# Will this change to a Trainium2 kernel pass its check?

The kernel runs 3 model parts in a row (gemma, jetmoe, whisper) on the 8 cores of one Trainium2 chip. It is written with Tile and Bass and kept as a source tree under src/, which a build step joins into one file. The check builds it, runs it in the instruction-level simulator with the race detector on, and compares the outputs with a reference. The source before the change passes.

## The change

~~~diff
--- a/src/common/plan.py
+++ b/src/common/plan.py
@@ -60,6 +60,7 @@
     "keep": _at(_GEMMA, "wd", 16384, 2048),
     "temp": _at(_GEMMA, "wd", 18432, 3584),
     "junk": _at(_GEMMA, "hid", 0, 4096),
+    "late_junk": _at(_GEMMA, "h2", 13824, 4096),
     "hs": _at(_GEMMA, "part0", 2048, 1408),
     "send": _at(_GEMMA, "work", 0, 8192),
     "dense_a": _at(_GEMMA, "hid", 0, 11264),
--- a/src/gemma/down.py
+++ b/src/gemma/down.py
@@ -2,7 +2,7 @@
 from src.common.handover import store_on_root
 from src.common.matmul import accumulate, copy, scaled_sum
 from src.common.norms import square_sum
-from src.common.types import ACT, ALU, DVE, N_CORES, P, ts
+from src.common.types import ACT, ALU, DVE, N_CORES, P, SP, ts
 from src.gemma.config import COLS, D, NF, ROOT_D
 from src.gemma.oproj import scale
 CHUNKS = [slice(at, min(at + 512, D)) for at in range(0, D, 512)]
@@ -29,5 +29,5 @@
     k.ex_out.everyone(k.out_all[t][:], own, **slots(1)).wait()
 def store(k, t):
     rows = k.out[P * t : P * t + P, :]
-    store_on_root(k, {ACT: [(rows, k.out_all[t][:].rearrange("p r c -> p (r c)"))]})
+    store_on_root(k, {SP: [(rows, k.out_all[t][:].rearrange("p r c -> p (r c)"))]})
 
--- a/src/jetmoe/config.py
+++ b/src/jetmoe/config.py
@@ -32,7 +32,7 @@
 RING = 11
 LATE = 5
 UP_START = 10
-HEAD = 4
+HEAD = 3
 GROUPS = ((0, 6), (6, 6), (12, 2), (14, 2))
 N_GROUPS = len(GROUPS)
 DOWN_BANKS = ((0, 3), (3, 3), (6, 3), (9, 3), (12, 2), (14, 2))
--- a/src/jetmoe/dispatch.py
+++ b/src/jetmoe/dispatch.py
@@ -13,12 +13,15 @@
 def turned_blocks(k, tokens):
     main = [k.x_main[:, tokens, n // 2, n % 2, :] for n in range(N_MAIN)]
     return main + [k.x_rest[:, tokens, j, :] for j in range(ND - N_MAIN)]
-def sum_squares(k, b):
-    square_sum(k.nc, k.x[b], k.ssq[:, b : b + 1], k.junk[:])
+def sum_squares(k, b, region="junk"):
+    junk = k.map.tile(region, f"junk{len(k.junk)}", [P, D])
+    k.junk.append(junk)
+    square_sum(k.nc, k.x[b], k.ssq[:, b : b + 1], junk[:])
+    k.map.free(region)
 def norm_scale(k, b):
-    ssq = k.ssq[:, b : b + 1]
-    k.nc.vector.tensor_scalar(ssq, ssq, 1.0 / D, EPS, ALU.mult, ALU.add)
-    rsqrt(k, k.rstd[:, b : b + 1], ssq)
+    col = slice(b, b + 1)
+    k.nc.vector.tensor_scalar(k.mean[:, col], k.ssq[:, col], 1.0 / D, EPS, ALU.mult, ALU.add)
+    rsqrt(k, k.rstd[:, col], k.mean[:, col])
 def x_blocks(k, b):
     return k.x[b].rearrange("p (q j) -> p j q", j=ND)
 def gather_place(k, j):
@@ -44,10 +47,10 @@
         )
 def take_slot_scales(k):
     return copy(k.nc, DVE, k.slot_rstd[:], slot_scales_place(k))
-def evacuate_gathered(k):
+def evacuate_gathered(k, numbers):
     banks = k.bank[k.map.banks("gathered") :]
-    for n, first in enumerate(range(0, ND, PER_BANK)):
-        js = slice(first, min(first + PER_BANK, ND))
+    for n in numbers:
+        js = slice(PER_BANK * n, min(PER_BANK * (n + 1), ND))
         src = SUMS.of_bank(banks[n], js.stop - js.start)
         if n % 2 == 0:
             gains = k.gT[:, js].rearrange("p (j s) -> p j s", s=1).to_broadcast(src.shape)
--- a/src/jetmoe/loads.py
+++ b/src/jetmoe/loads.py
@@ -1,7 +1,7 @@
 import concourse.bass as bass
 from src.common.registers import by_core
 from src.common.stream import Load, by_partition, by_tile, whole
-from src.common.types import ACT, N_CORES, P, ts
+from src.common.types import ACT, N_CORES, P, SP, ts
 from src.jetmoe.config import COLS, D, DOWN, MAIN, ND, N_MAIN, N_PIECES, OWN, PIECE, QOWN, TB
 def load_gates(k):
     loads = [whole(k.gates, by_tile(k.ins["gates"])), whole(k.gT16, by_partition(k.ins["g_m"]))]
@@ -37,8 +37,8 @@
 def load_ring(k, first, end, after=None):
     k.stream.section(f"ring{first}", [k.ring.feed(first, k.pieces[first:end])], after=after)
 def keep_own_rows(k, b):
-    for _, rank in k.net.topology.arms(ACT):
-        k.nc.scalar.dma_start(out=k.sx[OWN + b : P : TB, :], in_=k.x[b][ts(rank, QOWN), :])
+    for _, rank in k.net.topology.arms(SP):
+        k.nc.sync.dma_start(out=k.sx[OWN + b : P : TB, :], in_=k.x[b][ts(rank, QOWN), :])
 def weight_pieces(ins):
     pieces = []
     for name in ("w_gate", "w_up"):
--- a/src/jetmoe/order.py
+++ b/src/jetmoe/order.py
@@ -57,8 +57,6 @@
     k.warm = Warm(k, make_zeros(k, "zeros"), lambda bank: k.bank[bank])
 def take_tile(k, b):
     gather_tile(k, b)
-    if b == TB - 1:
-        evacuate_gathered(k)
     sum_squares(k, b)
     keep_own_rows(k, b)
 def scale_tile(k, b):
@@ -70,20 +68,25 @@
     meanwhile()
     run(steps)
     shared_activate(k, b)
+FALL_BACK = "fall_back"
 def last_tile(k):
     for earlier in range(TB - 1):
         slot_scales(k, earlier)
-    registers(k)
     last_bank(k)
     k.tc.mark_branch_hint_location(FALL_BACK, "LikelyTaken", [PE, DVE, POOL])
-    take_tile(k, TB - 1)
+    gather_tile(k, TB - 1)
+    keep_own_rows(k, TB - 1)
+def last_scale(k):
+    sum_squares(k, TB - 1, "late_junk")
     scale_tile(k, TB - 1)
-    k.map.free("junk")
-FALL_BACK = "fall_back"
 def fall_back(k):
     with k.tc.If(k.overflows > 0, label=FALL_BACK):
+        last_scale(k)
         dense(k)
 def projections(k, *hand_over):
+    evacuate_gathered(k, (0, 1, 2, 4))
+    last_scale(k)
+    evacuate_gathered(k, (3, 5))
     place_experts(k)
     k.p = Pipeline(k)
     open_exchange(k, *hand_over)
--- a/src/jetmoe/plan.py
+++ b/src/jetmoe/plan.py
@@ -33,7 +33,7 @@
     k.groups = m.tile("early", "groups", [P, N_CORES + 1])
     k.limit = m.tile("early", "limit", [N_CORES + 1, 1], F32)
     k.flag = m.tile("early", "flag", [1, 1], I32)
-    k.ssq = m.tile("early", "ssq", [P, TB], F32)
+    k.ssq, k.mean = (m.tile("early", name, [P, TB], F32) for name in ("ssq", "mean"))
     k.rstd = m.tile("early", "rstd", [P, TB], F32)
     k.x_send = [(m.tile("early", f"x_send{i}", [P, 2, P]), m.tile("early", f"xr_send{i}", [16, 2, P])) for i in range(2)]
 def place_ring(k):
@@ -52,7 +52,7 @@
     k.hs = [m.tile("hs", f"hs{b}", [P, FSL]) for b in range(TB)]
     k.rs_wide = [m.tile("rows" if b == TB - 1 else "keep", f"rs_wide{b}", [P, 2, P]) for b in range(TB)]
     k.rs_parts = [m.tile("temp", name, [P, TB]) for name in ("rs_hi", "rs_lo")]
-    k.junk = m.tile("junk", "junk", [P, D])
+    k.junk = []
     k.bank = [m.bank("all", [P, 512], turn=i) for i in range(N_BANKS - 1)]
 def last_bank(k):
     k.bank.append(k.map.bank("all", [P, 512], turn=N_BANKS - 1))
--- a/src/jetmoe/routed.py
+++ b/src/jetmoe/routed.py
@@ -47,22 +47,19 @@
     return [(j, f) for b in range(banks) for j in range(HEAD) for f in range(PER_BANK * b, min(PER_BANK * (b + 1), NF))]
 UP_STARTED = -(-UP_START * NF // BLOCKS_PER_PIECE)
 def gate_projection(k, p):
-    cut, rows, wait = 6 * PER_BANK, HEAD + 2, k.nc.tensor.wait_ge
-    order = head(6) + [(j, f) for j in range(HEAD, rows) for f in range(cut)]
+    cut, rows, wait = 6 * PER_BANK, HEAD + 1, k.nc.tensor.wait_ge
+    order = head(6) + [(HEAD, f) for f in range(cut)]
     for fs in (range(cut, NF - 1), (NF - 1,)):
         order += [(j, f) for j in range(rows) for f in fs]
     order += [(j, f) for j in range(rows, ND) for f in range(NF)]
-    def last_tile():
+    def turn_all():
         slot_scales(k, TB - 1)
-        for _ in shared_products(k, TB - 1):
-            pass
-        k.last_shared.then_inc(p.tile3, 1)
-    def turn_all():
         wait(p.tile3, 3)
         shared_turn(k).then_inc(p.tile3, 1)
-    Projection(k, p, 0).run(
-        order, {(HEAD, 0): last_tile, (0, cut): turn_all, (0, NF - 1): lambda: wait(p.tile3, 5)}
-    )
+    for _ in shared_products(k, TB - 1):
+        pass
+    k.last_shared.then_inc(p.tile3, 1)
+    Projection(k, p, 0).run(order, {(HEAD, 0): turn_all, (0, NF - 1): lambda: wait(p.tile3, 5)})
 def up_projection_rest(k, p):
     for b in range(TB):
         j = UP_START + b
@@ -104,9 +101,9 @@
         k.shape_reg = nc.tensor.shape_register(0)
         nc.tensor.move_shape([k.shape_reg], [[(1, k.n_slots)]])
         gate_projection(k, p)
-        step(nc.vector, [(p.tile3, 1)], lambda: take_slot_scales(k), p.slots)
         shared_activate(k, TB - 1, p.tile3)
         step(nc.scalar, [(p.tile3, 4)], lambda: take_turned(k), p.tile3)
+        step(nc.vector, [(p.tile3, 4)], lambda: take_slot_scales(k), p.slots)
         activate_gate(k, p)
 def up_start_section(k, p):
     wait = k.nc.tensor.wait_ge
--- a/src/schedule.py
+++ b/src/schedule.py
@@ -12,7 +12,7 @@
 from src.jetmoe.loads import load_gates
 from src.jetmoe.order import (
     begin_ring, begin_start, end, fall_back, feed, finish_batch, first_part, fourth_part, last_tile, projections, rows,
-    scale_tile, second_part, share_tile, start_rows, take_tile, third_part,
+    registers, scale_tile, second_part, share_tile, start_rows, take_tile, third_part,
 )
 from src.jetmoe.plan import place_gates, place_x as place_x_jetmoe
 from src.whisper.config import D as D_WHISPER
@@ -58,6 +58,7 @@
     hand_on(2)
     scale_tile(j, 1)
     sum_parts(g, 3)
+    registers(j)
     share_tile(j, 1, lambda: share(g, 3, "z"))
     take_tile(j, 2)
     output_columns(g, 3)
@@ -65,10 +66,10 @@
     share_tile(j, 2, lambda: hand_on(3))
     feed(j, 10, g.ex_out.last_send)
     last_tile(j)
+    for t in range(NT):
+        store_gemma(g, t)
     end_gemma(g)
 def jetmoe(g, j, w):
-    for t in range(NT):
-        store_gemma(g, t)
     g.map.free("rows")
     fall_back(j)
     j.map.free("keep", "temp")
~~~

## Review

The diff moves the square sum and scale of the last tile from last_tile into projections and fall_back, and moves registers before share_tile(j, 1). This look at src/jetmoe/order.py, named in the diff, is to find out what surrounds those calls: in which order does last_tile make them, and what does registers touch there?

~~~text
$ cat -n src/jetmoe/order.py | sed -n '1,80p'
1	from src.common.order import Warm, make_zeros, run
2	from src.common.registers import by_core
3	from src.common.types import AF, DVE, N_CORES, PE, POOL
4	from src.jetmoe.combine import collect, owned_positions, owned_products, send_rows, sum_batch, weigh_rows, weigh_turn
5	from src.jetmoe.config import BATCHES, MAIN, RING, TB
6	from src.jetmoe.dispatch import (
7	    evacuate_gathered, gather_tile, norm_scale, slot_scales, slot_scales_prepare, sum_squares,
8	)
9	from src.jetmoe.down import down_section, down_start_section
10	from src.jetmoe.loads import keep_own_rows, load_own_gates, load_ring, load_shared, weight_pieces
11	from src.jetmoe.overflow import dense, load_flag, overflow_counts, overflow_flag, overflow_limits
12	from src.jetmoe.plan import (
13	    add_slots, last_bank, open_exchange, place_early, place_experts, place_ring, place_routed, place_send, place_start,
14	)
15	from src.jetmoe.route import (
16	    count_routed, load_slots_in_use, load_window_starts, make_tables, number_slots, owner_totals, pick_mine,
17	    window_starts,
18	)
19	from src.jetmoe.routed import Pipeline, gate_section, up_section, up_start_section
20	from src.jetmoe.shared import shared_activate, shared_gather, shared_products, shared_rows_exchange
21	def begin_ring(k):
22	    k.pieces, k.fed = weight_pieces(k.ins), 0
23	    place_ring(k)
24	def feed(k, end, after=None):
25	    add_slots(k, min(end, RING))
26	    load_ring(k, k.fed, end, after)
27	    k.fed = end
28	def first_part(k):
29	    place_early(k)
30	    load_shared(k)
31	    load_own_gates(k)
32	    rest = by_core(k, PE, k.nc.tensor, {"rest_at": lambda r: MAIN if r < N_CORES - 1 else 0})
33	    k.rest_at = rest["rest_at"]
34	    k.nc.scalar.preload_act_table(AF.Silu)
35	    make_tables(k)
36	    overflow_limits(k)
37	    count_routed(k)
38	def second_part(k):
39	    number_slots(k)
40	    pick_mine(k)
41	    owner_totals(k)
42	def third_part(k):
43	    window_starts(k)
44	    owned_products(k)
45	    overflow_counts(k)
46	    owned_positions(k)
47	    weigh_rows(k)
48	def fourth_part(k):
49	    overflow_flag(k)
50	    weigh_turn(k)
51	def registers(k):
52	    load_slots_in_use(k)
53	    load_flag(k)
54	    k.map.free("route")
55	def begin_start(k):
56	    place_start(k)
57	    k.warm = Warm(k, make_zeros(k, "zeros"), lambda bank: k.bank[bank])
58	def take_tile(k, b):
59	    gather_tile(k, b)
60	    if b == TB - 1:
61	        evacuate_gathered(k)
62	    sum_squares(k, b)
63	    keep_own_rows(k, b)
64	def scale_tile(k, b):
65	    norm_scale(k, b)
66	    slot_scales_prepare(k, b)
67	def share_tile(k, b, meanwhile=lambda: None):
68	    steps = shared_products(k, b)
69	    run(steps, 1)
70	    meanwhile()
71	    run(steps)
72	    shared_activate(k, b)
73	def last_tile(k):
74	    for earlier in range(TB - 1):
75	        slot_scales(k, earlier)
76	    registers(k)
77	    last_bank(k)
78	    k.tc.mark_branch_hint_location(FALL_BACK, "LikelyTaken", [PE, DVE, POOL])
79	    take_tile(k, TB - 1)
80	    scale_tile(k, TB - 1)
~~~

The order in src/jetmoe/order.py lines 1 to 80 shows registers frees "route" at line 54 and take_tile evacuated the gathered banks before the square sum at lines 60 to 62; fall_back and projections start after line 80. This look follows evacuate_gathered, slot_scales and slot_scales_prepare: which banks, tiles and orders do they use in src/jetmoe/dispatch.py?

~~~text
$ cat -n src/jetmoe/dispatch.py | sed -n '1,70p'
1	import concourse.bass as bass
2	from src.common.handover import Turned
3	from src.common.matmul import copy, evacuate_scaled
4	from src.common.norms import rsqrt, square_sum
5	from src.common.spread import split
6	from src.common.types import ACT, ALU, DVE, P
7	from src.jetmoe.config import CAP, COLS, D, EPS, MAIN, ND, N_MAIN, PER_BANK, STRIDE, SUMS, TB
8	def input_columns(k, block, t, own):
9	    for tile in k.x_send[t % 2]:
10	        block.release(tile)
11	    sources = [lambda j: own[:, j:MAIN:2], lambda j: own[:, bass.ds(k.rest_at + j, (COLS - MAIN) // 2, 2)]]
12	    Turned(k, block, k.g_own, "outT", t).send(sources, k.x_send[t % 2], (k.x_main[:, t], k.x_rest[:, t]))
13	def turned_blocks(k, tokens):
14	    main = [k.x_main[:, tokens, n // 2, n % 2, :] for n in range(N_MAIN)]
15	    return main + [k.x_rest[:, tokens, j, :] for j in range(ND - N_MAIN)]
16	def sum_squares(k, b):
17	    square_sum(k.nc, k.x[b], k.ssq[:, b : b + 1], k.junk[:])
18	def norm_scale(k, b):
19	    ssq = k.ssq[:, b : b + 1]
20	    k.nc.vector.tensor_scalar(ssq, ssq, 1.0 / D, EPS, ALU.mult, ALU.add)
21	    rsqrt(k, k.rstd[:, b : b + 1], ssq)
22	def x_blocks(k, b):
23	    return k.x[b].rearrange("p (q j) -> p j q", j=ND)
24	def gather_place(k, j):
25	    return SUMS.one(k.bank[k.map.banks("gathered") :], j)
26	def gather_tile(k, b):
27	    for j in range(ND):
28	        k.nc.tensor.matmul(
29	            gather_place(k, j), x_blocks(k, b)[:, j, :], k.pick[:, b, :],
30	            start=b == 0 and j % PER_BANK == 0, stop=b == TB - 1, skip_group_check=True,
31	        )
32	def slot_scales_prepare(k, b):
33	    parts = [part[:, b : b + 1] for part in k.rs_parts]
34	    split(k.nc, *parts, k.rstd[:, b : b + 1])
35	    for n, part in enumerate(parts):
36	        copy(k.nc, DVE, k.rs_wide[b][:, n], part.to_broadcast([P, P]))
37	def slot_scales_place(k):
38	    return k.bank[6][:, 2 * STRIDE : 2 * STRIDE + CAP]
39	def slot_scales(k, b):
40	    out = slot_scales_place(k)
41	    for n in range(2):
42	        k.nc.tensor.matmul(
43	            out, k.rs_wide[b][:, n], k.pick[:, b, :], start=False, stop=(b, n) == (TB - 1, 1), skip_group_check=True
44	        )
45	def take_slot_scales(k):
46	    return copy(k.nc, DVE, k.slot_rstd[:], slot_scales_place(k))
47	def evacuate_gathered(k):
48	    banks = k.bank[k.map.banks("gathered") :]
49	    for n, first in enumerate(range(0, ND, PER_BANK)):
50	        js = slice(first, min(first + PER_BANK, ND))
51	        src = SUMS.of_bank(banks[n], js.stop - js.start)
52	        if n % 2 == 0:
53	            gains = k.gT[:, js].rearrange("p (j s) -> p j s", s=1).to_broadcast(src.shape)
54	            k.nc.vector.tensor_tensor(k.hT[:, js, :], src, gains, ALU.mult)
55	        else:
56	            moves = [(k.hT[:, j, :], gather_place(k, j), j) for j in range(js.start, js.stop)]
57	            evacuate_scaled(k.nc, ACT, moves, k.gT)
~~~

The printed part of src/jetmoe/order.py ends at line 80, inside last_tile, and the diff puts the moved square sum into fall_back and projections below it. This look is to find out the remaining order there: what runs between fall_back, place_experts, the Pipeline and the sections, and what does it free?

~~~text
$ cat -n src/jetmoe/order.py | sed -n '80,140p'
80	    scale_tile(k, TB - 1)
81	    k.map.free("junk")
82	FALL_BACK = "fall_back"
83	def fall_back(k):
84	    with k.tc.If(k.overflows > 0, label=FALL_BACK):
85	        dense(k)
86	def projections(k, *hand_over):
87	    place_experts(k)
88	    k.p = Pipeline(k)
89	    open_exchange(k, *hand_over)
90	    gate_section(k, k.p)
91	    arrivals = shared_gather(k)
92	    up_start_section(k, k.p)
93	    load_window_starts(k)
94	    for arrival in arrivals:
95	        arrival.wait()
96	    place_routed(k)
97	    up_section(k, k.p)
98	    k.map.free("sg", "hs_all", "hs")
99	    place_send(k)
100	def start_rows(k):
101	    down_start_section(k, k.p)
102	def rows(k):
103	    down_section(k, k.p)
104	    k.map.free(*(f"slot{i}" for i in range(RING)), "routed")
105	    shared_rows_exchange(k)
106	    k.arrivals = [send_rows(k, i) for i in range(len(BATCHES))]
107	def finish_batch(k, i, hand_on):
108	    sum_batch(k, i, k.arrivals[i])
109	    hand_on(k, i)
110	    collect(k, i)
111	def end(k):
112	    k.ex.settle()
113	    k.map.free("rows", "early", "send", "arrive")
~~~

Lines 32 to 46 of src/jetmoe/dispatch.py show slot scales accumulating in bank 6, and line 80 to 99 of src/jetmoe/order.py show gate_section right after open_exchange. From gate_projection and HEAD in the diff, this look is to find out which banks the head writes, what tile3 counts, and who waits in src/jetmoe/routed.py.

~~~text
$ cat -n src/jetmoe/routed.py | sed -n '1,80p'
1	from src.common.ring import Blocks, Signals
2	from src.common.steps import critical, step
3	from src.common.types import AF, ALU, P
4	from src.jetmoe.config import (
5	    BLOCKS_PER_PIECE, CAP, HEAD, ND, NF, N_BANKS, N_GROUPS, N_PIECES, PER_BANK, SUMS, TB, UP_START,
6	)
7	from src.jetmoe.dispatch import slot_scales, take_slot_scales
8	from src.jetmoe.shared import (
9	    shared_activate, shared_down_products, shared_products, shared_turn, take_shared_rows, take_turned,
10	)
11	class Pipeline:
12	    def __init__(self, k):
13	        for name in ("started", "descending", "tile3", "slots", "scaled", "gated", "weighed", "upped", "filled", "summed", "taken", "sent"):
14	            setattr(self, name, k.sems.one(name))
15	        for name in ("full", "cut", "turned", "rows"):
16	            setattr(self, name, k.sems.many(name, N_GROUPS))
17	        self.freed = k.ring.freed
18	        self.signal = Signals()
19	def slots_matmul(k, out, lhsT, rhs, first, **how):
20	    if first:
21	        return k.nc.tensor.matmul(out, lhsT, rhs, skip_group_check=True, **how)
22	    reg = k.shape_reg
23	    return k.nc.tensor.matmul(
24	        out.shape_from_register(reg), lhsT, rhs.shape_from_register(reg), skip_group_check=True, **how
25	    )
26	class Projection:
27	    def __init__(self, k, p, phase):
28	        self.k, self.p, self.phase = k, p, phase
29	        self.blocks = Blocks(k.ring, k.nc.tensor, phase * N_PIECES, N_PIECES, BLOCKS_PER_PIECE)
30	    def run(self, order, before=()):
31	        k, p, phase = self.k, self.p, self.phase
32	        before = dict(before)
33	        for j, f in order:
34	            w = self.blocks.at(j * NF + f, P)
35	            before.pop((j, f), lambda: None)()
36	            b, slot = divmod(f, PER_BANK)
37	            mm = slots_matmul(
38	                k, SUMS.one(k.bank, f), w, k.hT[:, j, :],
39	                first=j == 0, start=j == 0 and slot == 0, stop=j == ND - 1,
40	            )
41	            sems = [p.started] if (phase, j, f) == (1, 0, 0) else []
42	            if j == ND - 1 and (slot == PER_BANK - 1 or f == NF - 1):
43	                sems.append(p.filled)
44	            p.signal(mm, *sems, *self.blocks.used(j * NF + f))
45	        assert not before
46	def head(banks):
47	    return [(j, f) for b in range(banks) for j in range(HEAD) for f in range(PER_BANK * b, min(PER_BANK * (b + 1), NF))]
48	UP_STARTED = -(-UP_START * NF // BLOCKS_PER_PIECE)
49	def gate_projection(k, p):
50	    cut, rows, wait = 6 * PER_BANK, HEAD + 2, k.nc.tensor.wait_ge
51	    order = head(6) + [(j, f) for j in range(HEAD, rows) for f in range(cut)]
52	    for fs in (range(cut, NF - 1), (NF - 1,)):
53	        order += [(j, f) for j in range(rows) for f in fs]
54	    order += [(j, f) for j in range(rows, ND) for f in range(NF)]
55	    def last_tile():
56	        slot_scales(k, TB - 1)
57	        for _ in shared_products(k, TB - 1):
58	            pass
59	        k.last_shared.then_inc(p.tile3, 1)
60	    def turn_all():
61	        wait(p.tile3, 3)
62	        shared_turn(k).then_inc(p.tile3, 1)
63	    Projection(k, p, 0).run(
64	        order, {(HEAD, 0): last_tile, (0, cut): turn_all, (0, NF - 1): lambda: wait(p.tile3, 5)}
65	    )
66	def up_projection_rest(k, p):
67	    for b in range(TB):
68	        j = UP_START + b
69	        p.up.run([(j, f) for f in range(NF - 1)])
70	        if b:
71	            k.nc.tensor.wait_ge(p.sent, b)
72	        p.up.run([(j, NF - 1)])
73	        shared_down_products(k, p, b)
74	    j = UP_START + TB
75	    p.up.run([(j, f) for f in range(NF)], {(j, NF - 1): lambda: k.nc.tensor.wait_ge(p.sent, TB)})
76	    p.up.run([(j, f) for j in range(UP_START + TB + 1, ND) for f in range(NF)])
77	def gate_banks():
78	    for b in range(N_BANKS):
79	        yield b, slice(PER_BANK * b, min(PER_BANK * (b + 1), NF))
80	def slot_scale(k, n):
~~~

Line 7 of src/jetmoe/dispatch.py imports PER_BANK, STRIDE, SUMS, CAP and ND from the configuration, and the diff changes HEAD there. This look at src/jetmoe/config.py is to find out the values, and with them which block shares bank 6 with the slot scales.

~~~text
$ cat -n src/jetmoe/config.py | sed -n '1,60p'
1	from src.common.matmul import Accumulators
2	from src.common.plan import BANKS
3	from src.common.types import EIGHT, N_CORES, P
4	T = 512
5	TB = T // P
6	D = 2048
7	ND = D // P
8	COLS = 288
9	MAIN = 256
10	N_MAIN = 2 * (D // COLS)
11	E = 8
12	F = 2816
13	NF = F // P
14	FS = 1408
15	FSL = FS // N_CORES
16	FSA, FSB = P, FSL - P
17	FSJ = FSL // 16
18	DSL = D // N_CORES
19	OWN = T // N_CORES
20	QOWN = OWN // TB
21	EPS = 1e-5
22	CAP = 168
23	WIN = 32
24	STRIDE = 170
25	PER_BANK = 3
26	SUMS = Accumulators(PER_BANK, CAP, STRIDE)
27	N_BANKS = 8
28	UNIT = 2048
29	PIECE = 2 * UNIT
30	N_PIECES = ND * F // PIECE
31	BLOCKS_PER_PIECE = PIECE // P
32	RING = 11
33	LATE = 5
34	UP_START = 10
35	HEAD = 4
36	GROUPS = ((0, 6), (6, 6), (12, 2), (14, 2))
37	N_GROUPS = len(GROUPS)
38	DOWN_BANKS = ((0, 3), (3, 3), (6, 3), (9, 3), (12, 2), (14, 2))
39	CUT_BANKS, TURN_BANKS, SUM_BANKS = (BANKS["jetmoe"][name] for name in ("cut", "turned", "sums"))
40	BATCHES = ((0,), (1,), (2, 3))
41	IN_SBUF = (2, 4, 8)
42	DOWN = (
43	    [(r, 2, 0, 16) for r in range(0, 10, 2)]
44	    + [(r, 4, 0, 6) for r in range(10, 22, 4)]
45	    + [(10, 3, 6, 10), (13, 3, 6, 10)]
46	    + [(16, 3, 6, 6), (19, 3, 6, 6)]
47	    + [(16, 3, 12, 4), (19, 2, 12, 4), (21, 1, 12, 4)]
48	)
49	COMPLETE = (7, 11, 14, 14)
50	SEND_BEHIND = 2 * N_PIECES + COMPLETE[1]
51	def input_shard_spec():
52	    return {
53	        "w_gate": (EIGHT, None, None),
54	        "w_up": (EIGHT, None, None),
55	        "w_down": (EIGHT, None, None),
56	        "w_sg": (None, EIGHT),
57	        "w_su": (None, EIGHT),
58	        "w_sd": (None, EIGHT),
59	    }
60	def batch_columns(i):
~~~

The diff moves the take_slot_scales step in the gate section after take_turned, with its wait changed from tile3 at 1 to tile3 at 4. This look is to find out the rest of the section in src/jetmoe/routed.py: what stands ahead of each step on its engine, and where is the slots semaphore waited for?

~~~text
$ cat -n src/jetmoe/routed.py | sed -n '80,150p'
80	def slot_scale(k, n):
81	    return k.slot_rstd[:].rearrange("p (f s) -> p f s", f=1).to_broadcast([P, n, CAP])
82	def activate_gate(k, p):
83	    nc, mult = k.nc, ALU.mult
84	    for b, fs in gate_banks():
85	        n = fs.stop - fs.start
86	        src, sg, scale = SUMS.of_bank(k.bank[b], n), k.sg[:, fs, :], slot_scale(k, n)
87	        waits = [(p.slots, 1), (p.filled, b + 1)]
88	        step(nc.vector, waits, lambda: nc.vector.tensor_tensor(sg, src, scale, mult), p.scaled)
89	        step(nc.scalar, [(p.scaled, b + 1)], lambda: nc.scalar.activation(sg, sg, AF.Silu), p.gated)
90	    for b, fs in gate_banks():
91	        sg, scale = k.sg[:, fs, :], slot_scale(k, fs.stop - fs.start)
92	        step(nc.vector, [(p.gated, b + 1)], lambda: nc.vector.tensor_tensor(sg, sg, scale, mult), p.weighed)
93	def multiply_up(k, p):
94	    for b, fs in gate_banks():
95	        src, dst, sg = SUMS.of_bank(k.bank[b], fs.stop - fs.start), k.hid[:, fs, :], k.sg[:, fs, :]
96	        waits = [(p.weighed, b + 1), (p.filled, N_BANKS + b + 1)]
97	        step(k.nc.vector, waits, lambda: k.nc.vector.tensor_tensor(dst, src, sg, ALU.mult), p.upped)
98	def gate_section(k, p):
99	    nc = k.nc
100	    slots = k.ring.holding(0, N_PIECES)
101	    used = [k.hsT, *k.hs, k.sg_shared, k.rstd, k.const.ident, k.sg, k.hT, k.slot_rstd, *k.bank]
102	    used += [k.rs_wide[-1], k.pick, k.ws, k.x_main, k.x_rest]
103	    with critical(k, "gate", {(p.tile3, 5): used + slots}):
104	        k.shape_reg = nc.tensor.shape_register(0)
105	        nc.tensor.move_shape([k.shape_reg], [[(1, k.n_slots)]])
106	        gate_projection(k, p)
107	        step(nc.vector, [(p.tile3, 1)], lambda: take_slot_scales(k), p.slots)
108	        shared_activate(k, TB - 1, p.tile3)
109	        step(nc.scalar, [(p.tile3, 4)], lambda: take_turned(k), p.tile3)
110	        activate_gate(k, p)
111	def up_start_section(k, p):
112	    wait = k.nc.tensor.wait_ge
113	    freed = {(0, PER_BANK * b): lambda b=b: wait(p.scaled, b + 1) for b in range(N_BANKS)}
114	    slots = k.ring.holding(N_PIECES, N_PIECES + UP_STARTED)
115	    with critical(k, "up_start", {(p.started, 1): [k.hT, *k.bank, *slots]}):
116	        p.up = Projection(k, p, 1)
117	        p.up.run(head(N_BANKS) + [(j, f) for j in range(HEAD, UP_START) for f in range(NF)], freed)
118	def up_section(k, p):
119	    slots = k.ring.holding(N_PIECES + UP_STARTED - 1, 2 * N_PIECES)
120	    done = {
121	        (p.sent, TB): [k.s_send, k.hs_all, k.wsd],
122	        (p.summed, TB): [k.hid, k.warm.zeros, *k.bank, *slots],
123	        (p.upped, N_BANKS): [k.sg, k.hT],
124	    }
125	    with critical(k, "up", done):
126	        up_projection_rest(k, p)
127	        take_shared_rows(k, p)
128	        multiply_up(k, p)
~~~

NF 22 and PER_BANK 3 (config lines 13 and 25) with routed.py lines 36 to 38 put block 18 at bank 6 slot 0, and slot_scales_place is bank 6 slot 2. The hazards are block (0, 20) overwriting slot scales unread, the tile3 counts, the late_junk bytes, the rows placement, the store queue and the registers order. For the first two: where are tile3 and p.slots raised?

~~~text
$ grep -rnE 'tile3|p\.slots|\.slots\b|last_shared|slot_rstd|late_junk|slot_scales_place|"junk"|\.rstd\b|BANKS = |"gathered"|overflows|"rows"|"h2"|n_slots\b' src
src/jetmoe/dispatch.py:21:    rsqrt(k, k.rstd[:, b : b + 1], ssq)
src/jetmoe/dispatch.py:25:    return SUMS.one(k.bank[k.map.banks("gathered") :], j)
src/jetmoe/dispatch.py:34:    split(k.nc, *parts, k.rstd[:, b : b + 1])
src/jetmoe/dispatch.py:37:def slot_scales_place(k):
src/jetmoe/dispatch.py:40:    out = slot_scales_place(k)
src/jetmoe/dispatch.py:46:    return copy(k.nc, DVE, k.slot_rstd[:], slot_scales_place(k))
src/jetmoe/dispatch.py:48:    banks = k.bank[k.map.banks("gathered") :]
src/jetmoe/config.py:27:N_BANKS = 8
src/jetmoe/config.py:38:DOWN_BANKS = ((0, 3), (3, 3), (6, 3), (9, 3), (12, 2), (14, 2))
src/jetmoe/config.py:39:CUT_BANKS, TURN_BANKS, SUM_BANKS = (BANKS["jetmoe"][name] for name in ("cut", "turned", "sums"))
src/jetmoe/overflow.py:32:    (k.overflows,) = load_values(k, k.flag[0:1, 0:1], [PE, DVE, ACT, POOL, SP], 0, 1, "counts are not negative")
src/jetmoe/overflow.py:44:        diagonal(k, scratch, k.rstd[:, b : b + 1])
src/jetmoe/route.py:72:    (k.n_slots,) = load_values(k, k.starts[0:1, E : E + 1], [PE], 16, CAP, CLAMPED)
src/jetmoe/shared.py:14:    k.last_shared = accumulate(k.nc, out, pairs[half:], first=False)
src/jetmoe/shared.py:17:    rs, sg, hs = k.rstd[:, b : b + 1], k.sg_shared, k.hs[b]
src/jetmoe/order.py:81:    k.map.free("junk")
src/jetmoe/order.py:84:    with k.tc.If(k.overflows > 0, label=FALL_BACK):
src/jetmoe/order.py:113:    k.map.free("rows", "early", "send", "arrive")
src/jetmoe/plan.py:37:    k.rstd = m.tile("early", "rstd", [P, TB], F32)
src/jetmoe/plan.py:42:    for n in range(len(k.ring.slots), end):
src/jetmoe/plan.py:43:        k.ring.slots.append(k.map.tile(f"slot{n}", f"slot{n}", [P, PIECE]))
src/jetmoe/plan.py:46:    k.sx = m.tile("rows", "sx", [P, D])
src/jetmoe/plan.py:47:    k.hT = m.tile("rows", "hT", [P, ND, CAP])
src/jetmoe/plan.py:48:    k.hsT = m.tile("rows", "hsT", [P, 2, T])
src/jetmoe/plan.py:49:    k.s_send = m.tile("rows", "s_send", [P, TB, DSL])
src/jetmoe/plan.py:50:    k.slot_rstd = m.tile("rows", "slot_rstd", [P, CAP], F32)
src/jetmoe/plan.py:51:    k.sg_shared = m.tile("rows", "sg_shared", [P, FSL], F32)
src/jetmoe/plan.py:53:    k.rs_wide = [m.tile("rows" if b == TB - 1 else "keep", f"rs_wide{b}", [P, 2, P]) for b in range(TB)]
src/jetmoe/plan.py:55:    k.junk = m.tile("junk", "junk", [P, D])
src/jetmoe/routed.py:13:        for name in ("started", "descending", "tile3", "slots", "scaled", "gated", "weighed", "upped", "filled", "summed", "taken", "sent"):
src/jetmoe/routed.py:15:        for name in ("full", "cut", "turned", "rows"):
src/jetmoe/routed.py:59:        k.last_shared.then_inc(p.tile3, 1)
src/jetmoe/routed.py:61:        wait(p.tile3, 3)
src/jetmoe/routed.py:62:        shared_turn(k).then_inc(p.tile3, 1)
src/jetmoe/routed.py:64:        order, {(HEAD, 0): last_tile, (0, cut): turn_all, (0, NF - 1): lambda: wait(p.tile3, 5)}
src/jetmoe/routed.py:81:    return k.slot_rstd[:].rearrange("p (f s) -> p f s", f=1).to_broadcast([P, n, CAP])
src/jetmoe/routed.py:87:        waits = [(p.slots, 1), (p.filled, b + 1)]
src/jetmoe/routed.py:101:    used = [k.hsT, *k.hs, k.sg_shared, k.rstd, k.const.ident, k.sg, k.hT, k.slot_rstd, *k.bank]
src/jetmoe/routed.py:103:    with critical(k, "gate", {(p.tile3, 5): used + slots}):
src/jetmoe/routed.py:105:        nc.tensor.move_shape([k.shape_reg], [[(1, k.n_slots)]])
(70 lines in all)
~~~

Line 101 to 110 of src/jetmoe/routed.py call shared_activate with tile3 and take_turned, imported from src/jetmoe/shared.py at line 8. This look at that file is to find out on which engines tile3 is raised and waited for there.

~~~text
$ cat -n src/jetmoe/shared.py | sed -n '1,75p'
1	from src.common.matmul import accumulate, copy, turn
2	from src.common.steps import step
3	from src.common.types import ACT, AF, ALU, BF16, N_CORES, P, ts
4	from src.jetmoe.config import DSL, FSA, FSB, FSJ, FSL, OWN, TB
5	from src.jetmoe.dispatch import turned_blocks
6	def shared_bank(k, b):
7	    return k.bank[k.map.banks("shared")[b]]
8	def shared_products(k, b):
9	    out = shared_bank(k, b)[:, 0 : 2 * FSL].rearrange("p (n f) -> p n f", n=2)
10	    pairs = [(x, k.ws[:, :, n, :]) for n, x in enumerate(turned_blocks(k, b))]
11	    half = len(pairs) // 2
12	    accumulate(k.nc, out, pairs[:half], last=False)
13	    yield
14	    k.last_shared = accumulate(k.nc, out, pairs[half:], first=False)
15	def shared_activate(k, b, sem=None):
16	    nc, bank = k.nc, shared_bank(k, b)
17	    rs, sg, hs = k.rstd[:, b : b + 1], k.sg_shared, k.hs[b]
18	    def by_block(ap):
19	        return ap.rearrange("p (i j) -> p j i", j=FSJ)
20	    def activate():
21	        return nc.scalar.activation(sg[:], bank[:, 0:FSL], AF.Silu, scale=rs)
22	    def multiply():
23	        out, up = hs[:].rearrange("p (j i) -> p j i", j=FSJ), by_block(bank[:, FSL : 2 * FSL])
24	        return nc.vector.scalar_tensor_tensor(out, up, rs, by_block(sg[:]), ALU.mult, ALU.mult)
25	    step(nc.scalar, [(sem, 1)] if sem else [], activate, sem)
26	    step(nc.vector, [(sem, 2)] if sem else [], multiply, sem)
27	def turned_places(k):
28	    bank = k.bank[k.map.banks("shared_turned")][:].bitcast(BF16).rearrange("p (a b q) -> p a b q", a=2, b=TB)
29	    return bank[:, 0], bank[0:FSB, 1]
30	def shared_turn(k):
31	    for place, f in zip(turned_places(k), (slice(0, FSA), slice(FSA, FSL))):
32	        last = turn(k.nc, k.const.ident, [(place[:, b, :], hs[:, f]) for b, hs in enumerate(k.hs)])
33	    return last
34	def take_turned(k):
35	    for a, (place, rows) in enumerate(zip(turned_places(k), (FSA, FSB))):
36	        last = copy(k.nc, ACT, k.hsT[0:rows, a, :].rearrange("p (b q) -> p b q", b=TB), place)
37	    return last
38	def shared_gather(k):
39	    nj = P // 16
40	    return [
41	        k.ex.everyone(
42	            k.hs_all[:, js, :], src, tracked=True, repeat="R (j i) f -> S (R i) j f", sizes={"j": js.stop - js.start}
43	        )
44	        for src, js in ((k.hsT[:, 0, :], slice(0, nj)), (k.hsT[0:FSB, 1, :], slice(nj, FSJ)))
45	    ]
46	def shared_down_place(k):
47	    return k.bank[k.map.banks("shared_rows")][:, 512 - DSL : 512]
48	def shared_down_products(k, p, b):
49	    for j in range(FSJ):
50	        mm = k.nc.tensor.matmul(
51	            shared_down_place(k), k.hs_all[:, j, ts(b, P)], k.wsd[:, j, :],
52	            start=False, stop=j == FSJ - 1, skip_group_check=True,
53	        )
54	        p.signal(mm, *[p.summed] * (j == FSJ - 1))
55	def take_shared_rows(k, p):
56	    act, place = k.nc.scalar, shared_down_place(k)
57	    for b in range(TB):
58	        rows, last = k.s_send[:, b, :], b == TB - 1
59	        step(act, [(p.summed, b + 1)], lambda: act.copy(rows, place), p.sent if last else p.taken)
60	        if not last:
61	            step(act, [(p.taken, b + 1)], lambda: act.activation(place, k.warm.zeros[:, 0:DSL], AF.Copy), p.sent)
62	def shared_rows_exchange(k):
63	    sx = k.sx[0:OWN, :].rearrange("m (r f) -> m r f", r=N_CORES)
64	    k.ex.everyone(sx, k.s_send[:], tracked=True, rearrange="R (S i) b f -> S (i b) R f").wait()
~~~

The diff adds late_junk at 13824 of "h2" with length 4096 in src/common/plan.py. This look is to find out which other regions lie on those bytes.

~~~text
$ cat -n src/common/plan.py | sed -n '1,80p'
1	SBUF_BYTES = 212_832
2	BANK_BYTES = 2048
3	N_BANKS = 8
4	def _stack(base, sizes):
5	    spans = {}
6	    for name, size in sizes.items():
7	        spans[name] = (base, size)
8	        base += size
9	    return spans
10	def _end(spans, name):
11	    return sum(spans[name])
12	_GEMMA = _stack(
13	    0,
14	    {
15	        "x": 18432,
16	        "xT": 18432,
17	        "wqkv": 18432,
18	        "mixT": 18432,
19	        "wo": 9216,
20	        "h2": 18432,
21	        "wr": 9216,
22	        "w0": 24576,
23	        "w1": 24576,
24	        "w2": 24576,
25	        "work": 22400,
26	        "keep": 4288,
27	        "gates": 256,
28	    },
29	)
30	_ALL = {"const": (_end(_GEMMA, "gates"), 1568)}
31	def _at(spans, name, offset, size):
32	    return (spans[name][0] + offset, size)
33	_GEMMA |= {
34	    "wd": (0, 41472),
35	    "hid": (41472, 9216),
36	    "part0": (50688, 4608),
37	    "parts": _at(_GEMMA, "h2", 0, 9216),
38	    "part1": _at(_GEMMA, "h2", 9216, 4608),
39	    "rows": _at(_GEMMA, "w2", 0, 18432),
40	    "mine": _at(_GEMMA, "w2", 18432, 4736),
41	}
42	def _slots(*places):
43	    spans = [_at(_GEMMA, name, offset + 8192 * i, 8192) for name, offset, count in places for i in range(count)]
44	    return {f"slot{i}": span for i, span in enumerate(spans)}
45	_JETMOE = {
46	    **_slots(("mixT", 0, 3), ("w0", 0, 3), ("w1", 0, 1), ("wr", 0, 1), ("wd", 0, 3)),
47	    "xT": _at(_GEMMA, "w1", 8192, 16384),
48	    "xrest": _at(_GEMMA, "mixT", 24576, 2048),
49	    "shared": _at(_GEMMA, "work", 0, 16896),
50	    "early": _at(_GEMMA, "work", 16896, 5504),
51	    "gates": _GEMMA["gates"],
52	    "route": _at(_GEMMA, "h2", 13824, 4512),
53	    "zeros": _at(_GEMMA, "wr", 8192, 1024),
54	    "routed": _at(_GEMMA, "w1", 8192, 16384),
55	    "rows": (24576, 16256),
56	    "hs_all": _at(_GEMMA, "hid", 0, 11264),
57	    "arrive": _at(_GEMMA, "h2", 0, 8192),
58	    "near": _at(_GEMMA, "h2", 8192, 10240),
59	    "sg": _at(_GEMMA, "rows", 0, 14784),
60	    "keep": _at(_GEMMA, "wd", 16384, 2048),
61	    "temp": _at(_GEMMA, "wd", 18432, 3584),
62	    "junk": _at(_GEMMA, "hid", 0, 4096),
63	    "hs": _at(_GEMMA, "part0", 2048, 1408),
64	    "send": _at(_GEMMA, "work", 0, 8192),
65	    "dense_a": _at(_GEMMA, "hid", 0, 11264),
66	    "dense_b": _at(_GEMMA, "rows", 0, 11264),
67	    "dense_w": _GEMMA["h2"],
68	}
69	_WHISPER = {
70	    "x": _at(_GEMMA, "mine", 3584, 2560),
71	    "load1": _at(_JETMOE, "sg", 0, 18432),
72	    "load2": _JETMOE["hs_all"],
73	    "load3": _at(_JETMOE, "shared", 8192, 8704),
74	    "keep": _GEMMA["keep"],
75	    "temp": _at(_GEMMA, "mine", 0, 3584),
76	    "w_mid": _at(_JETMOE, "slot0", 0, 17408),
77	    "small": _at(_JETMOE, "slot0", 17408, 8192),
78	    "w_up": _at(_JETMOE, "slot3", 0, 18432),
79	    "land2": _at(_JETMOE, "slot3", 18432, 6144),
80	    "w_down": _at(_JETMOE, "slot6", 0, 15872),
~~~

The DVE multiply raises tile3 to 3 (shared.py 26), shared_turn on PE follows and raises it to 4 (routed.py 60 to 62), and the changed DVE copy waits at 4; the printed part of the 70 lines does not settle more. late_junk lies on route, near and dense_w in common/plan.py. Blocks.at precedes every gate matmul: can its waits in src/common/ring.py, imported by routed.py, order PE behind DVE?

~~~text
$ cat -n src/common/ring.py | sed -n '1,75p'
1	from dataclasses import dataclass
2	@dataclass
3	class Feed:
4	    ring: "Ring"
5	    first: int
6	    sources: list
7	    def listed(self):
8	        return self.ring.holding(self.first, self.first + len(self.sources))
9	    def load(self, sync):
10	        ring = self.ring
11	        for i, (src, shape) in enumerate(self.sources, self.first):
12	            if i >= ring.count:
13	                sync.wait_ge(ring.freed, i - ring.count + 1)
14	            size = 1
15	            for extent in shape:
16	                size *= extent
17	            dst = ring.slots[i % ring.count][:, 0:size]
18	            if len(shape) == 2:
19	                dst = dst.rearrange("p (a d) -> p a d", a=shape[0])
20	            sync.dma_start(out=dst, in_=src).then_inc(ring.fed[i % ring.count], 16)
21	class Ring:
22	    def __init__(self, sems, count):
23	        self.count, self.slots = count, []
24	        self.fed = sems.many("fed", count)
25	        self.freed = sems.one("freed")
26	    def holding(self, first, end):
27	        return [self.slots[i % self.count] for i in range(first, min(end, first + self.count))]
28	    def feed(self, first, sources):
29	        return Feed(self, first, sources)
30	    def take(self, engine, i):
31	        engine.wait_ge(self.fed[i % self.count], 16 * (i // self.count + 1))
32	        return self.slots[i % self.count]
33	class Signals:
34	    def __init__(self):
35	        self.owed = []
36	    def __call__(self, instruction, *sems):
37	        queue = [*self.owed, *sems]
38	        if queue:
39	            instruction.then_inc(queue[0], 1)
40	        self.owed = queue[1:]
41	class Blocks:
42	    def __init__(self, ring, engine, first, count, per_piece):
43	        self.ring, self.engine, self.first, self.per_piece = ring, engine, first, per_piece
44	        self.left, self.pieces = [per_piece] * count, []
45	    def at(self, n, width):
46	        i, at = divmod(n, self.per_piece)
47	        while len(self.pieces) <= i:
48	            self.pieces.append(self.ring.take(self.engine, self.first + len(self.pieces)))
49	        return self.pieces[i][:, at * width : (at + 1) * width]
50	    def used(self, n):
51	        i = n // self.per_piece
52	        self.left[i] -= 1
53	        return [] if self.left[i] else [self.ring.freed]
~~~

The answer from src/common/ring.py lines 30 to 32 and 45 to 49 is no: each take waits for the fed count that line 20 raises on a load, so a PE block waits for weights, not DVE. The store, feed and registers hazards remain. This look at src/schedule.py, named in the diff, asks what stands around feed, last_tile, end_gemma and projections.

~~~text
$ cat -n src/schedule.py | sed -n '25,100p'
25	    attention_half(g)
26	    place_gates(j)
27	    load_gates(j)
28	    first_units(g)
29	    begin_ring(j)
30	    feed(j, 6)
31	    other_units(g, 1)
32	    g.map.free("w1")
33	    feed(j, 7)
34	    other_units(g, 2)
35	def gemma_to_jetmoe(g, j):
36	    place_x_jetmoe(j)
37	    place_output(g, j.x_main, j.x_rest)
38	    j.x = in_place(g.out_all, D_JETMOE)
39	    def hand_on(t):
40	        input_columns(j, g.ex_out, t, g.x1[:, t, :])
41	    first_part(j)
42	    feed(j, 8)
43	    down_tile(g, 0, hand_on)
44	    down_tile(g, 1, hand_on)
45	    second_part(j)
46	    down_tile(g, 2, hand_on)
47	    third_part(j)
48	    down_tile(g, 3, hand_on, lambda: fourth_part(j))
49	    g.map.free("wd", "hid")
50	    g.ex_out.release(g.part[0])
51	    g.map.free("part0")
52	    begin_start(j)
53	    take_tile(j, 0)
54	    scale_tile(j, 0)
55	    share_tile(j, 0)
56	    output_columns(g, 2)
57	    take_tile(j, 1)
58	    hand_on(2)
59	    scale_tile(j, 1)
60	    sum_parts(g, 3)
61	    share_tile(j, 1, lambda: share(g, 3, "z"))
62	    take_tile(j, 2)
63	    output_columns(g, 3)
64	    scale_tile(j, 2)
65	    share_tile(j, 2, lambda: hand_on(3))
66	    feed(j, 10, g.ex_out.last_send)
67	    last_tile(j)
68	    end_gemma(g)
69	def jetmoe(g, j, w):
70	    for t in range(NT):
71	        store_gemma(g, t)
72	    g.map.free("rows")
73	    fall_back(j)
74	    j.map.free("keep", "temp")
75	    feed(j, len(j.pieces) - LATE)
76	    place_x(w)
77	    projections(j, w.x_landing)
78	def jetmoe_to_whisper(j, w):
79	    def hand_on(k, i):
80	        cols = batch_columns(i)
81	        n = min(cols.stop, D_WHISPER) - cols.start
82	        if n > 0:
83	            to_everyone(k.ex, w.x_landing, slice(cols.start, cols.start + n), k.near[i][0:OWN:TB, 0, 0:n])
84	    place_first(w)
85	    load_first(w)
86	    start_rows(j)
87	    feed(j, len(j.pieces))
88	    rows(j)
89	    place_middle(w)
90	    w.warm = Warm(w, j.warm.zeros)
91	    before_x(w)
92	    for i in range(len(BATCHES)):
93	        finish_batch(j, i, hand_on)
94	    end(j)
95	def whisper(j, w):
96	    open_exchange(w)
97	    place_small(w)
98	    place_late(w)
99	    first_norm(w)
100	    self_attention(w)
~~~

src/schedule.py lines 38, 72 and 74 to 77 answer: out_all backs j.x, and gemma rows and jetmoe keep and temp are freed before projections, where last_scale would now read x[3] and write rs_parts from "temp"; slot10 of common/plan.py line 46 covers temp's bytes and feed at line 75 may load it. Where are free and tile of the map defined in src/common?

~~~text
$ grep -rnE 'class (Map|Memory|Plan|Regions|Spans)|def (tile|free|bank|banks|release|_release|place|in_place|span|settle|critical|step)\b|\.release\(|release|overlap|alias|self\.(live|tiles|regions|spans|pools?|used|held|last|open)\b' src/common
src/common/handover.py:4:def in_place(tiles, width):
src/common/arena.py:25:    def tile(self, layer, region, name, shape, dtype):
src/common/arena.py:33:    def bank(self, layer, bank, shape, dtype, name):
src/common/arena.py:40:    def tile(self, region, name, shape, dtype=BF16):
src/common/arena.py:44:    def free(self, *regions):
src/common/arena.py:47:    def banks(self, what):
src/common/arena.py:49:    def bank(self, what, shape, dtype=F32, turn=0):
src/common/order.py:47:    def settle(self):
src/common/steps.py:2:def critical(k, name, done):
src/common/steps.py:4:def step(engine, waits, issue, raises=None):
src/common/exchange.py:102:    def release(self, tile):
src/common/exchange.py:106:    def settle(self):
src/common/context.py:7:        self.tc, self.held = tc, {}
src/common/context.py:9:        if name not in self.held:
src/common/context.py:10:            self.held[name] = self.tc.alloc_semaphore(name)
src/common/context.py:11:        return self.held[name]
~~~

The grep pointed to tile and free in src/common/arena.py lines 40 and 44 but printed no bodies, so the accesses after the frees stay open. Bank 6 is worked through: 20 = 3 times 6 plus 2, so block 20 occupies the slot-scale columns; only DVE copies them, after tile3 reaches 4, while PE does not wait for that copy. Does the check report this conflict?

## Verdict

1. The change runs shared_products before the head, puts slot_scales(TB - 1) into turn_all at block (3, 0), and moves the DVE copy take_slot_scales behind tile3 at 4.
2. Slot scales lie in bank 6 at column 340, 168 wide (dispatch.py 37 to 38, config.py 22 to 26). Block 20 is slot 2 of bank 6 (routed.py 36 to 38); block (0, 18) opens that bank with start=True.
3. Before, DVE copied at tile3 1, ahead of its multiply that raised tile3 to 3 (shared.py 25 to 26). PE waited for 3 in turn_all just before (0, 18), so the copy preceded the overwrite.
4. Now the copy follows the multiply and needs 4, raised by PE's shared_turn. PE then issues block row 3 for 18 blocks and (0, 18) to (0, 20). The wait for 5 comes only at (0, 21), and ACT's take_turned raises it, not DVE. Ring waits concern loads (ring.py 30 to 32). Nothing orders the copy before the overwrite: a data race.
5. The tile3 counts still reach 5 in sequence, so these waits form no cycle.
6. Open: x[3] and rs_parts are used in projections after their regions are freed (schedule.py 72 to 77), with slot10 over temp; arena.py bodies were not read. Room in "early", the late_junk neighbours in time, the SP store queue and the earlier registers also stay open. Step 4 weighs most.

Forecast: data race.

## The check

~~~text
tile_stack_gemma_jetmoe_whisper.py: 50 modules, 3276 lines
E   concourse.bass_interp.WorkerRaceCondition: Worker process crashed during simulation: 1 (exit code 1), 2 (exit code 1), 3 (exit code 1), 4 (exit code 1), 5 (exit code 1), 6 (exit code 1), 7 (exit code 1), 8 (exit code 1)
E   Worker 1 raised bass_rust.PsumBankConflict: PSUM bank conflict (core 0): PE WRITE(jetmoe_all_130_3825) and the earlier DVE READ(jetmoe_all_130_3825) both use PSUM bank 6, partitions 0-31, and nothing orders them: the earlier instruction is DVE instruction #304 and engine PE is only synchronized with DVE instructions through #303. Two engines may not access one 2048-byte PSUM bank within the same 32-partition quadrant at the same time, reads included and whether or not their bytes overlap (here partitions 0-127 on DVE and 0-127 on PE): the bank is one single-ported RAM per partition and the hardware does not arbitrate. On trn2 the NEFF runs to completion and NRT reports TRAINIUM_NC_ERROR_TYPE_PSUM_COLLISION (NRT_EXEC_COMPLETED_WITH_ERR, code 1004), a colliding read can return corrupted data and a colliding Activation or DVE write is mostly dropped; measured for every pairing of a PE write, an Activation read or write and a DVE read or write in one block, clean across quadrants and across banks. Order the two with a semaphore wait, or put them on different banks. (neuron-cc's sched
E   Prior Instruction I-7188 : DVE TensorCopy wait:S[Activation_88]>=117 out=[dt.float32@jetmoe_slot_rstd_3807_set:[[168, 128], [1, 168]]] in=[dt.float32@jetmoe_all_130_3825_set+340:[[512, 128], [1, 168]]]  update:S[slots]++1 layer=timed_kernel
E   Current Instruction I-6891 :  PE Matmult out=[dt.float32@jetmoe_all_130_3825_set:[[512, 128], [1, 168]]] in=[dt.bfloat16@jetmoe_hT_3804_set:[[2688, 128], [1, 168]], dt.bfloat16@jetmoe_slot0_2299_set+2304:[[4096, 128], [1, 128]]] start_tensor_calc=True stop_tensor_calc=False tile_size=(128, 128) tile_position=(0, 0)  layer=timed_kernel
E   Prior READ AP: PhysicalAccessPattern(ap=[[512, 128], [1, 168]], offset=340, dtype=dt.float32, dynamic_ap_info=None, memref='jetmoe_all_130_3825', memsetref='jetmoe_all_130_3825_set', shape_register=None, bass_ap=None)
E   Current WRITE AP: PhysicalAccessPattern(ap=[[512, 128], [1, 168]], offset=0, dtype=dt.float32, dynamic_ap_info=None, memref='jetmoe_all_130_3825', memsetref='jetmoe_all_130_3825_set', shape_register=None, bass_ap=None)
E   Prior Instruction Traceback:
E     File "test_sim_stack_gemma_jetmoe_whisper.py", line 1161, in test_tile_stack_gemma_jetmoe_whisper
E       _rtest()
E     File "test_sim_stack_gemma_jetmoe_whisper.py", line 867, in test_tile_stack_gemma_jetmoe_whisper
E       _ret = tile_stack_gemma_jetmoe_whisper_kernel(tc, ins, outs)
E     File "src/main.py:17, in tile_stack_gemma_jetmoe_whisper_kernel
E       schedule__run_program(*layers)
E     File "src/schedule.py:112, in schedule__run_program
E       schedule__jetmoe(g, j, w)
E     File "src/schedule.py:78, in schedule__jetmoe
E       jetmoe_order__projections(j, w.x_landing)
E     File "src/jetmoe/order.py:93, in jetmoe_order__projections
E       jetmoe_routed__gate_section(k, k.p)
E     File "src/jetmoe/routed.py:106, in jetmoe_routed__gate_section
E       common_steps__step(nc.vector, [(p.tile3, 4)], lambda: jetmoe_dispatch__take_slot_scales(k), p.slots)
E     File "src/common/steps.py:7, in common_steps__step
E       done = issue()
E     File "src/jetmoe/routed.py:106, in <lambda>
E       common_steps__step(nc.vector, [(p.tile3, 4)], lambda: jetmoe_dispatch__take_slot_scales(k), p.slots)
E     File "src/jetmoe/dispatch.py:49, in jetmoe_dispatch__take_slot_scales
E       return common_matmul__copy(k.nc, common_types__DVE, k.slot_rstd[:], jetmoe_dispatch__slot_scales_place(k))
E     File "src/common/matmul.py:14, in common_matmul__copy
E       return nc.vector.tensor_copy(out, in_) if engine == common_types__DVE else nc.scalar.copy(out=out, in_=in_)
E   Current Instruction Traceback:
E     File "test_sim_stack_gemma_jetmoe_whisper.py", line 1161, in test_tile_stack_gemma_jetmoe_whisper
E       _rtest()
E     File "test_sim_stack_gemma_jetmoe_whisper.py", line 867, in test_tile_stack_gemma_jetmoe_whisper
E       _ret = tile_stack_gemma_jetmoe_whisper_kernel(tc, ins, outs)
E     File "src/main.py:17, in tile_stack_gemma_jetmoe_whisper_kernel
E       schedule__run_program(*layers)
E     File "src/schedule.py:112, in schedule__run_program
E       schedule__jetmoe(g, j, w)
E     File "src/schedule.py:78, in schedule__jetmoe
E       jetmoe_order__projections(j, w.x_landing)
...
E       mm = jetmoe_routed__slots_matmul(
E     File "src/jetmoe/routed.py:21, in jetmoe_routed__slots_matmul
E       return k.nc.tensor.matmul(out, lhsT, rhs, skip_group_check=True, **how)
E   (The other workers' errors are in this exception's `raised`, and on stderr.)
1 failed
~~~

## Finding the cause

The check reported a PE matmul write in bank 6 at offset 0 unordered behind the DVE copy at offset 340, which raises slots. A PE wait on slots before block (0, cut) would order them. This look at the changed src/jetmoe/routed.py asks whether PE can wait there without closing a cycle.

~~~text
$ cat -n src/jetmoe/routed.py | sed -n '48,108p'
48	UP_STARTED = -(-UP_START * NF // BLOCKS_PER_PIECE)
49	def gate_projection(k, p):
50	    cut, rows, wait = 6 * PER_BANK, HEAD + 1, k.nc.tensor.wait_ge
51	    order = head(6) + [(HEAD, f) for f in range(cut)]
52	    for fs in (range(cut, NF - 1), (NF - 1,)):
53	        order += [(j, f) for j in range(rows) for f in fs]
54	    order += [(j, f) for j in range(rows, ND) for f in range(NF)]
55	    def turn_all():
56	        slot_scales(k, TB - 1)
57	        wait(p.tile3, 3)
58	        shared_turn(k).then_inc(p.tile3, 1)
59	    for _ in shared_products(k, TB - 1):
60	        pass
61	    k.last_shared.then_inc(p.tile3, 1)
62	    Projection(k, p, 0).run(order, {(HEAD, 0): turn_all, (0, NF - 1): lambda: wait(p.tile3, 5)})
63	def up_projection_rest(k, p):
64	    for b in range(TB):
65	        j = UP_START + b
66	        p.up.run([(j, f) for f in range(NF - 1)])
67	        if b:
68	            k.nc.tensor.wait_ge(p.sent, b)
69	        p.up.run([(j, NF - 1)])
70	        shared_down_products(k, p, b)
71	    j = UP_START + TB
72	    p.up.run([(j, f) for f in range(NF)], {(j, NF - 1): lambda: k.nc.tensor.wait_ge(p.sent, TB)})
73	    p.up.run([(j, f) for j in range(UP_START + TB + 1, ND) for f in range(NF)])
74	def gate_banks():
75	    for b in range(N_BANKS):
76	        yield b, slice(PER_BANK * b, min(PER_BANK * (b + 1), NF))
77	def slot_scale(k, n):
78	    return k.slot_rstd[:].rearrange("p (f s) -> p f s", f=1).to_broadcast([P, n, CAP])
79	def activate_gate(k, p):
80	    nc, mult = k.nc, ALU.mult
81	    for b, fs in gate_banks():
82	        n = fs.stop - fs.start
83	        src, sg, scale = SUMS.of_bank(k.bank[b], n), k.sg[:, fs, :], slot_scale(k, n)
84	        waits = [(p.slots, 1), (p.filled, b + 1)]
85	        step(nc.vector, waits, lambda: nc.vector.tensor_tensor(sg, src, scale, mult), p.scaled)
86	        step(nc.scalar, [(p.scaled, b + 1)], lambda: nc.scalar.activation(sg, sg, AF.Silu), p.gated)
87	    for b, fs in gate_banks():
88	        sg, scale = k.sg[:, fs, :], slot_scale(k, fs.stop - fs.start)
89	        step(nc.vector, [(p.gated, b + 1)], lambda: nc.vector.tensor_tensor(sg, sg, scale, mult), p.weighed)
90	def multiply_up(k, p):
91	    for b, fs in gate_banks():
92	        src, dst, sg = SUMS.of_bank(k.bank[b], fs.stop - fs.start), k.hid[:, fs, :], k.sg[:, fs, :]
93	        waits = [(p.weighed, b + 1), (p.filled, N_BANKS + b + 1)]
94	        step(k.nc.vector, waits, lambda: k.nc.vector.tensor_tensor(dst, src, sg, ALU.mult), p.upped)
95	def gate_section(k, p):
96	    nc = k.nc
97	    slots = k.ring.holding(0, N_PIECES)
98	    used = [k.hsT, *k.hs, k.sg_shared, k.rstd, k.const.ident, k.sg, k.hT, k.slot_rstd, *k.bank]
99	    used += [k.rs_wide[-1], k.pick, k.ws, k.x_main, k.x_rest]
100	    with critical(k, "gate", {(p.tile3, 5): used + slots}):
101	        k.shape_reg = nc.tensor.shape_register(0)
102	        nc.tensor.move_shape([k.shape_reg], [[(1, k.n_slots)]])
103	        gate_projection(k, p)
104	        shared_activate(k, TB - 1, p.tile3)
105	        step(nc.scalar, [(p.tile3, 4)], lambda: take_turned(k), p.tile3)
106	        step(nc.vector, [(p.tile3, 4)], lambda: take_slot_scales(k), p.slots)
107	        activate_gate(k, p)
108	def up_start_section(k, p):
~~~

Yes, PE can wait there: block (0, cut) follows turn_all at line 58, which raises the tile3 count of 4 that the DVE copy at line 106 needs, and that copy has no need of any later PE block. Does a PE wait for slots at 1 before block (0, cut) cure the bank conflict, and does another error then appear?

The message names PSUM bank 6: the PE write at offset 0 is unordered against the DVE TensorCopy that reads 168 columns at offset 340 and raises slots. That copy is take_slot_scales at src/jetmoe/routed.py line 106; the write is the first gate block of bank 6, block (0, cut) with cut 18, in gate_projection. The old tile3 wait of 3 directly before that block covered the copy, because DVE made the copy before the multiply that raised tile3 to 3. The change moved turn_all to (HEAD, 0) and moved the copy behind tile3 at 4, which PE raises itself in shared_turn. PE then runs the HEAD row over 18 blocks and opens bank 6 with no wait on the copy; its next tile3 wait, for 5, stands at (0, NF - 1) and follows ACT.

~~~diff
--- a/src/jetmoe/routed.py
+++ b/src/jetmoe/routed.py
@@ -59,7 +59,8 @@
     for _ in shared_products(k, TB - 1):
         pass
     k.last_shared.then_inc(p.tile3, 1)
-    Projection(k, p, 0).run(order, {(HEAD, 0): turn_all, (0, NF - 1): lambda: wait(p.tile3, 5)})
+    before = {(HEAD, 0): turn_all, (0, cut): lambda: wait(p.slots, 1), (0, NF - 1): lambda: wait(p.tile3, 5)}
+    Projection(k, p, 0).run(order, before)
 def up_projection_rest(k, p):
     for b in range(TB):
         j = UP_START + b
~~~

The check likely passes: PE opens bank 6 after the DVE copy has raised slots, and the copy depends on tile3 at 4, which PE raises before that wait, so no cycle arises. The accesses to x[3] and rs_parts after their regions are freed remain the likely place for any further error.

~~~text
tile_stack_gemma_jetmoe_whisper.py: 50 modules, 3277 lines
Relative error of output 0 in the simulator: 7.934e-03
Relative error of output 1 in the simulator: 8.977e-03
Relative error of output 2 in the simulator: 1.011e-02
1 passed
~~~

## Why

In src/jetmoe/routed.py the change moved turn_all, with PE's wait for tile3 at 3, from block (0, cut) to (HEAD, 0), and moved the DVE copy take_slot_scales behind the multiply that raises tile3 to 3. PE could then write bank 6 while the slot scales at offset 340 were unread. Step 4 found this missing order but called it a data race; the check reported PsumBankConflict between that copy and block (0, 18) at offset 0, whose columns do not overlap. Adding only a PE wait for slots at 1 before (0, cut) made the check pass.

In these versions, the first gate matmul in bank 6 held where PE had waited on a count raised by the DVE copy or a later DVE instruction, and failed where its last DVE-raised count came from before the copy.

Read before the verdict: src/jetmoe/order.py:1-80, src/jetmoe/dispatch.py:1-70, src/jetmoe/order.py:80-140, src/jetmoe/routed.py:1-80, src/jetmoe/config.py:1-60, src/jetmoe/routed.py:80-150, src/jetmoe/shared.py:1-75, src/common/plan.py:1-80, src/common/ring.py:1-75, src/schedule.py:25-100.
